# Will this change to a Trainium2 kernel pass its check?

The kernel runs 4 model parts in a row (eva02, gmlpl, whispd, pythia410) on the 8 cores of one Trainium2 chip. It is written with Tile and Bass and kept as a source tree under src/, which a build step joins into one file. The check builds it, runs it in the instruction-level simulator with the race detector on, and compares the outputs with a reference. The source before the change passes.

## The change

~~~diff
--- a/src/eva02/attention.py
+++ b/src/eva02/attention.py
@@ -6,8 +6,9 @@
 from src.eva02 import config as c
 HALF = c.TOKENS // 2
 class Pipeline:
-    def __init__(self, env, p, k, wave, warmers=0):
+    def __init__(self, env, p, k, wave, warmers=0, beside=None):
         self.env, self.nc, self.p, self.k, self.w = env, env.nc, p, k, p.w[wave]
+        self.beside = beside
         self.warmers = warmers
         self.units = [(slot, h) for slot in c.WAVES[wave] for h in range(c.HEADS)]
         self.n = len(self.units)
@@ -91,7 +92,7 @@
                 self.maximum(0)
                 self.exponential(0)
                 self.scores(1)
-                warm(self.env, self.s, self.k, 8)
+                self.beside(self.s) if self.beside else warm(self.env, self.s, self.k, 6)
             if r + 1 < self.n:
                 self.maximum(r + 1)
                 self.exponential(r + 1)
--- a/src/eva02/steps.py
+++ b/src/eva02/steps.py
@@ -7,7 +7,7 @@
 from src.eva02 import ffn, front, own
 def project(env, k, p):
     pairs, a = env.arena.pairs, env.arena
-    w, wb = p.w["a"], p.w["b"]
+    w = p.w["a"]
     with Section(env, "eva_front") as s:
         warm(env, s, k, 12)
         tabs = front.Tables(env, s, p, k)
@@ -18,31 +18,36 @@
         tabs.turn(ready)
         kr = front.Rotation(env, s, p, p.raw[:], p.kk[:], slice(0, c.TOKENS), a.pair(2, front.HALF), p.turnsin[0][:])
         qa = front.Rotation(env, s, p, w.raw[:], w.q[:], slice(0, 256), a.bank(3, 256), p.turnsin[1][:, :256])
-        qb = front.Rotation(env, s, p, wb.raw[:], wb.q[:], slice(256, 640), a.bank(1, 384), p.turnsin[0][:, :384])
         qa.swap(qraw, ready)
         kr.swap(raw, ready)
-        qbraw = front.queries(env, s, p, wb, 0, raw, None)
         kr.cosine(raw, tabs.done, on_pool=True)
         qa.cosine(qraw, tabs.done)
         qa.sine()
         kr.sine()
         qa.add()
         kr.add()
-        vdone = front.values(env, s, p, tabs.copied, ready)
-        qb.swap(qbraw)
-        qb.cosine(qbraw, tabs.done)
-        qb.sine(kr.done)
-        qb.add()
         s.keep(kr.done, p.raw, p.kk)
         s.keep(qa.done, w.raw, w.q)
-        s.keep(qb.done, wb.raw, wb.q)
-        s.keep(s.now("pe"), p.ht, p.wk, p.wq, p.wv, p.rot, k.ident)
-        s.keep(vdone, p.v, pairs[3], pairs[4])
-        s.keep([qb.read, qbraw], pairs[0])
+        s.keep(s.now("pe"), p.ht, p.wk, p.wq, p.rot, k.ident)
+        s.keep(raw, pairs[0])
         s.keep([qa.read, qraw], pairs[1])
         s.keep(kr.read, pairs[2])
-        s.keep(qb.done, *p.turnsin, p.cos, p.sin, p.cols.cols)
-        s.keep(vdone, p.cols.cols, p.bq8)
+        s.keep(tabs.copied, pairs[3])
+        s.keep(ready, pairs[3], pairs[4])
+        s.keep(s.now("dve"), *p.turnsin, p.cos, p.sin, p.cols.cols, p.rot, p.bq8)
+def late_projections(env, s, p, k, pipe):
+    a, wb = env.arena, p.w["b"]
+    vdone = front.values(env, s, p, None, None)
+    qbraw = front.queries(env, s, p, wb, 4, None, None)
+    qb = front.Rotation(env, s, p, wb.raw[:], wb.q[:], slice(256, 640), a.bank(5, 384), p.turnsin[0][:, :384])
+    qb.swap(qbraw)
+    qb.cosine(qbraw, None)
+    qb.sine()
+    qb.add()
+    pipe.mixed[-1], pipe.copied[-2], pipe.copied[-1], s.bank7 = vdone, qbraw, qb.read, vdone
+    s.keep(qb.done, wb.raw, wb.q, p.turnsin[0], p.cos, p.sin)
+    s.keep(s.now("pe"), p.ht, p.wq, p.wv, p.rot)
+    s.keep([vdone, qbraw], p.v, p.bq8)
 def columns(env, k, *sets):
     with Section(env, "columns") as s:
         free = None
--- a/src/schedule.py
+++ b/src/schedule.py
@@ -32,7 +32,8 @@
 TO_DRAM = "R (b a) d -> S b (R a) d"
 def program(env, k, stream, e, g, w, q):
     ea, eb, ga, gb = e.w["a"], e.w["b"], g.w["a"], g.w["b"]
-    pa, pb = Pipeline(env, e, k, "a", 2), Pipeline(env, e, k, "b", 2)
+    pb = Pipeline(env, e, k, "b", 2)
+    pa = Pipeline(env, e, k, "a", 2, lambda s: eva.late_projections(env, s, e, k, pa))
     e.cols2.clear(env)
     w.cols.clear(env)
     eload.first(env, e, stream)
@@ -40,13 +41,13 @@
     eload.second(env, e, stream)
     wload.source(env, w, stream)
     eva.project(env, k, e)
-    eva.columns(env, k, e.cols2, w.cols)
     Source(env, w, k, env.fill)
     eload.third(env, e, stream)
     gload.weights(env, g, stream)
     with meet(env, "a", ea.land[:]) as m:
         eva.attend(env, pa)
         m.scatter(ea.part[:], a=16)
+    eva.columns(env, k, e.cols2, w.cols)
     k.select(env)
     with meet(env, "a", ea.rows[:]) as m:
         eva.attend(env, pb, 3)
~~~

## Review

Nothing has been printed beyond the change itself, which moves the value and second query projections from project into a callback inside the attention pipeline. This read of src/eva02/attention.py is to show how the pipeline uses banks, mixed, copied and the warm slot. Which waits do units 0 and 1 take?

~~~text
$ cat -n src/eva02/attention.py | sed -n '1,80p'
1	from concourse.mybir import AluOpType as Alu
2	from concourse.mybir import ActivationFunctionType as Act
3	from src.common.env import AX
4	from src.common.section import wait
5	from src.common.warm import warm
6	from src.eva02 import config as c
7	HALF = c.TOKENS // 2
8	class Pipeline:
9	    def __init__(self, env, p, k, wave, warmers=0):
10	        self.env, self.nc, self.p, self.k, self.w = env, env.nc, p, k, p.w[wave]
11	        self.warmers = warmers
12	        self.units = [(slot, h) for slot in c.WAVES[wave] for h in range(c.HEADS)]
13	        self.n = len(self.units)
14	        self.round, self.turn, self.pair_of = 0, 0, []
15	    def use(self, s):
16	        self.s = s
17	        self.scored, self.top, self.expd, self.normed, self.turned, self.copied, self.valued = ({} for _ in range(7))
18	        self.mixed, self.freed = {}, [None, None]
19	        return self
20	    def take(self):
21	        pair, self.turn = self.turn % 2, self.turn + 1
22	        return pair, self.freed[pair]
23	    def give(self, pair, tick):
24	        self.freed[pair] = tick
25	    def scores(self, u):
26	        slot, h = self.units[u]
27	        nc, p, rows = self.nc, self.p, slice(64 * h, 64 * h + 64)
28	        pair, free = self.take()
29	        self.pair_of.append(pair)
30	        ps = self.env.arena.pair(pair, HALF)
31	        wait(nc.tensor, free)
32	        for i in range(2):
33	            mm = nc.tensor.matmul(ps[:, i, :], lhsT=self.w.q[rows, u // 2 * 128:(u // 2 + 1) * 128], rhs=p.kk[rows, i * HALF:(i + 1) * HALF], start=True, stop=True)
34	        t = self.scored[u] = self.s.pe(mm)
35	        self.s.keep(t, self.w.q, p.kk, self.env.arena.pairs[pair])
36	    def maximum(self, u):
37	        nc, p, pair = self.nc, self.p, self.pair_of[u]
38	        wait(nc.vector, self.scored.get(u), self.expd.get(u - 2))
39	        t = self.top[u] = self.s.dve(nc.vector.tensor_reduce(out=p.neg[u % 2][:], in_=self.env.arena.pair(pair, HALF), axis=AX.XY, op=Alu.max, negate=True))
40	        self.s.keep(t, p.neg[u % 2], self.env.arena.pairs[pair])
41	    def exponential(self, u):
42	        nc, p, pair, i = self.nc, self.p, self.pair_of[u], u % 2
43	        wait(nc.scalar, self.top.get(u), self.turned.get(u - 2))
44	        t = self.expd[u] = self.s.act(nc.scalar.activation(out=p.p[i][:].rearrange("p (i n) -> p i n", i=2), in_=self.env.arena.pair(pair, HALF), func=Act.Exp, bias=p.neg[i][:], accum_out=p.sum[i][:]))
45	        self.give(pair, t)
46	        self.s.keep(t, p.neg[i], p.p[i], p.sum[i], self.env.arena.pairs[pair])
47	    def normalize(self, u):
48	        nc, p, i = self.nc, self.p, u % 2
49	        wait(nc.vector, self.expd.get(u))
50	        wait(nc.vector, self.s.dve(nc.vector.reciprocal(p.sum[i][:], p.sum[i][:])))
51	        t = self.normed[u] = self.s.dve(nc.vector.tensor_scalar(out=p.p[i][:], in0=p.p[i][:], scalar1=p.sum[i][:], scalar2=None, op0=Alu.mult))
52	        self.s.keep(t, p.p[i], p.sum[i])
53	    def transpose(self, u):
54	        nc, p = self.nc, self.p
55	        pt = self.env.arena.bank16(4 + u % 2, c.TOKENS)
56	        wait(nc.tensor, self.normed.get(u), self.copied.get(u - 2))
57	        for j in range(c.SLOTS):
58	            mm = nc.tensor.transpose(pt[:, j * 128:(j + 1) * 128], p.p[u % 2][:, j * 128:(j + 1) * 128], self.k.ident[:])
59	        t = self.turned[u] = self.s.pe(mm)
60	        self.s.keep(t, p.p[u % 2], self.k.ident, self.env.arena.pairs[2])
61	    def copy(self, u):
62	        nc, p, i = self.nc, self.p, u % 2
63	        pt = self.env.arena.bank16(4 + i, c.TOKENS)
64	        if u % 3 == 0 or self.env.fill.left:
65	            wait(nc.vector, self.turned.get(u), self.valued.get(u - 2))
66	            t = self.s.dve(nc.vector.tensor_copy(p.pt[i][:], pt))
67	        else:
68	            wait(nc.scalar, self.turned.get(u), self.valued.get(u - 2))
69	            t = self.s.act(nc.scalar.copy(p.pt[i][:], pt))
70	        self.copied[u] = t
71	        self.s.keep(t, p.pt[i], self.env.arena.pairs[2])
72	    def values(self, u):
73	        slot, h = self.units[u]
74	        nc, p, rows, w = self.nc, self.p, slice(64 * h, 64 * h + 64), self.w
75	        mix = self.env.arena.bank(6, 128)
76	        wait(nc.tensor, self.copied.get(u), self.mixed.get(u // 2 - 1))
77	        for j in range(c.SLOTS):
78	            mm = nc.tensor.matmul(mix[rows, :], lhsT=p.v[:, j, rows], rhs=p.pt[u % 2][:, j * 128:(j + 1) * 128], start=j == 0, stop=j == c.SLOTS - 1)
79	        t = self.valued[u] = self.s.pe(mm)
80	        self.s.keep(t, p.v, p.pt[u % 2], self.env.arena.pairs[3])
~~~

Lines 53 to 80 of src/eva02/attention.py show that transposes write banks 4 and 5, values write bank 6, and unit 0 looks up copied[-2] and mixed[-1], both set by the new callback. This read of src/eva02/front.py is to show the helper functions. Which banks, engines and waits do values, queries and Rotation use?

~~~text
$ cat -n src/eva02/front.py | sed -n '80,159p'
80	            wait(nc.scalar, turned[kt], tables.free)
81	            ready.append(s.act(nc.scalar.activation(out=p.ht[:, kt, :], in_=ps, func=Act.Identity, scale=g, bias=b)))
82	        else:
83	            wait(nc.vector, turned[kt])
84	            ready.append(s.dve(nc.vector.tensor_scalar(out=p.ht[:, kt, :], in0=ps, scalar1=g, scalar2=b, op0=Alu.mult, op1=Alu.add)))
85	    s.keep(turned[-1], *p.x, *p.xn)
86	    s.keep(ready, p.ga)
87	    return ready
88	def keys_queries(env, s, p, w, ready):
89	    nc, a = env.nc, env.arena
90	    ps, pq = a.pair(0, HALF), a.bank(2, w.n * 128)
91	    t0 = w.slots[0] * 128
92	    for kt in range(c.KT):
93	        wait(nc.tensor, ready[:3], ready[kt])
94	        for h in range(2):
95	            mm = nc.tensor.matmul(ps[:, h, :], lhsT=p.wk[:, kt, :], rhs=p.ht[:, kt, h * HALF:(h + 1) * HALF], start=kt == 0, stop=kt == c.KT - 1)
96	        if kt == c.KT - 1:
97	            t = s.pe(mm)
98	        mm = nc.tensor.matmul(pq, lhsT=p.wq[:, kt, :], rhs=p.ht[:, kt, t0:t0 + w.n * 128], start=kt == 0, stop=kt == c.KT - 1)
99	    wait(nc.scalar, t)
100	    raw = s.act(nc.scalar.activation(out=p.raw[:].rearrange("p (h n) -> p h n", h=2), in_=ps, func=Act.Identity, bias=p.cols("b_k")))
101	    wait(nc.vector, s.pe(mm))
102	    qraw = s.dve(nc.vector.tensor_scalar(out=w.raw[:], in0=pq, scalar1=p.cols("b_q"), scalar2=0.125, op0=Alu.add, op1=Alu.mult))
103	    return raw, qraw
104	class Rotation:
105	    def __init__(self, env, s, p, src, dst, cols, ps, tmp):
106	        self.env, self.s, self.p, self.src, self.dst, self.cols, self.ps, self.tmp = env, s, p, src, dst, cols, ps, tmp
107	        self.two = len(ps.shape) == 3
108	    def view(self, t):
109	        return t.rearrange("p (h n) -> p h n", h=2) if self.two else t
110	    def swap(self, raw, free=None):
111	        nc = self.env.nc
112	        wait(nc.tensor, raw, free)
113	        if self.two:
114	            for h in range(2):
115	                mm = nc.tensor.matmul(self.ps[:, h, :], lhsT=self.p.rot[:], rhs=self.src[:, h * HALF:(h + 1) * HALF], start=True, stop=True)
116	        else:
117	            mm = nc.tensor.matmul(self.ps, lhsT=self.p.rot[:], rhs=self.src, start=True, stop=True)
118	        self.swapped = self.s.pe(mm)
119	    def cosine(self, raw, tables, on_pool=False):
120	        nc = self.env.nc
121	        engine, mark = (nc.gpsimd, self.s.pool) if on_pool else (nc.vector, self.s.dve)
122	        wait(engine, raw, tables)
123	        self.first = mark(engine.tensor_tensor(out=self.dst, in0=self.src, in1=self.p.cos[:, self.cols], op=Alu.mult))
124	    def sine(self, before=None):
125	        nc = self.env.nc
126	        wait(nc.vector, self.swapped, before)
127	        self.read = self.s.dve(nc.vector.tensor_tensor(out=self.view(self.tmp), in0=self.ps, in1=self.view(self.p.sin[:, self.cols]), op=Alu.mult))
128	    def add(self):
129	        wait(self.env.nc.vector, self.first, self.read)
130	        self.done = self.s.dve(self.env.nc.vector.tensor_tensor(out=self.dst, in0=self.dst, in1=self.tmp, op=Alu.add))
131	        return self.done
132	def queries(env, s, p, w, bank, free, ready):
133	    nc = env.nc
134	    t0, n = w.slots[0] * 128, w.n * 128
135	    ps = env.arena.bank(bank, n)
136	    wait(nc.tensor, free, ready)
137	    for kt in range(c.KT):
138	        mm = nc.tensor.matmul(ps, lhsT=p.wq[:, kt, :], rhs=p.ht[:, kt, t0:t0 + n], start=kt == 0, stop=kt == c.KT - 1)
139	    wait(nc.scalar, s.pe(mm))
140	    return s.act(nc.scalar.activation(out=w.raw[:], in_=ps, func=Act.Identity, scale=0.125, bias=p.bq8[:]))
141	def values(env, s, p, free, ready):
142	    nc, a = env.nc, env.arena
143	    wait(nc.tensor, free, ready)
144	    for i in range(c.SLOTS):
145	        ps = a.bank(6 + i // 4, 512)[:, (i % 4) * 128:(i % 4 + 1) * 128]
146	        for kt in range(c.KT):
147	            mm = nc.tensor.matmul(ps, lhsT=p.ht[:, kt, i * 128:(i + 1) * 128], rhs=p.wv[:, kt, :], start=kt == 0, stop=kt == c.KT - 1)
148	        if i == 3:
149	            t = s.pe(mm)
150	    wait(nc.scalar, t)
151	    a1 = s.act(nc.scalar.copy(p.v[:, 0:4, :].rearrange("p i e -> p (i e)"), a.bank(6)))
152	    wait(nc.scalar, s.pe(mm))
153	    return s.act(nc.scalar.copy(p.v[:, 4, :], a.bank(7, 128)))
~~~

The order of sections in src/schedule.py decides which tiles are live across the new callback. This read is of src/schedule.py before the change. What stands between project and attend?

~~~text
$ cat -n src/schedule.py | sed -n '1,80p'
1	from concourse import mybir
2	from concourse.mybir import dt
3	from src.common.constants import Constants
4	from src.common.env import Env
5	from src.common.exchange import SPREAD, STATS, meet
6	from src.common.stream import Stream
7	from src.common.warm import Fill
8	from src.eva02 import config as ec
9	from src.eva02 import load as eload
10	from src.eva02 import steps as eva
11	from src.eva02.attention import Pipeline
12	from src.eva02.pieces import Pieces as EvaPieces
13	from src.eva02.plan import Plan as EvaPlan
14	from src.gmlpl import config as gc
15	from src.gmlpl import load as gload
16	from src.gmlpl import steps as gmlp
17	from src.gmlpl.pieces import Pieces as GmlpPieces
18	from src.gmlpl.plan import Plan as GmlpPlan
19	from src.pythia410 import cache as pcache
20	from src.pythia410 import config as pc
21	from src.pythia410 import load as pload
22	from src.pythia410 import steps as pythia
23	from src.pythia410.plan import Plan as PythiaPlan
24	from src.whispd import config as wc
25	from src.whispd import enter as wenter
26	from src.whispd import load as wload
27	from src.whispd import steps as whisp
28	from src.whispd.plan import Plan as WhispPlan
29	from src.whispd.source import Source
30	ZONES = (("const", 1792), ("front", 43520), ("main", 22528), ("wave_a", 33920), ("wave_b", 44288), ("side", 58496), ("link", 8192))
31	ORDERED = {mybir.EngineType.PE, mybir.EngineType.Activation, mybir.EngineType.DVE, mybir.EngineType.Pool}
32	TO_DRAM = "R (b a) d -> S b (R a) d"
33	def program(env, k, stream, e, g, w, q):
34	    ea, eb, ga, gb = e.w["a"], e.w["b"], g.w["a"], g.w["b"]
35	    pa, pb = Pipeline(env, e, k, "a", 2), Pipeline(env, e, k, "b", 2)
36	    e.cols2.clear(env)
37	    w.cols.clear(env)
38	    eload.first(env, e, stream)
39	    wload.mask(env, w)
40	    eload.second(env, e, stream)
41	    wload.source(env, w, stream)
42	    eva.project(env, k, e)
43	    eva.columns(env, k, e.cols2, w.cols)
44	    Source(env, w, k, env.fill)
45	    eload.third(env, e, stream)
46	    gload.weights(env, g, stream)
47	    with meet(env, "a", ea.land[:]) as m:
48	        eva.attend(env, pa)
49	        m.scatter(ea.part[:], a=16)
50	    k.select(env)
51	    with meet(env, "a", ea.rows[:]) as m:
52	        eva.attend(env, pb, 3)
53	        eva.own_rows(env, k, e, "a", pb)
54	        m.gather(ea.xn[:], SPREAD, a=16)
55	    wload.attention_weights(env, w, stream, after=ea.x1)
56	    with meet(env, "b", eb.land[:]) as m:
57	        eva.attend(env, pb)
58	        m.scatter(eb.part[:], a=16)
59	    with meet(env, "a", ea.st_all[:]) as m:
60	        eva.gate(env, k, e, "a")
61	        m.gather(ea.st_rows[:], STATS)
62	    wload.ffn_weights(env, w, stream, after=ea.ht)
63	    with meet(env, "b", eb.rows[:]) as m:
64	        eva.own_rows(env, k, e, "b", 2)
65	        m.gather(eb.xn[:], SPREAD, a=16)
66	    with meet(env, "a", ea.land[:]) as m:
67	        eva.down(env, k, e, "a")
68	        m.scatter(ea.part[:], a=16)
69	    eva.gate(env, k, e, "b", [0])
70	    with meet(env, "a", ga.rows[:], env.y0[0:2]) as m:
71	        eva.finish(env, k, e, "a", 2)
72	        gmlp.norm_rows(env, g, "a", ea.out)
73	        m.gather(ga.xn[:], SPREAD, a=16)
74	        m.gather(ea.out[:], TO_DRAM, a=16)
75	    eva.gate(env, k, e, "b", [1])
76	    gmlp.ahead(env, k, g)
77	    with meet(env, "a", ga.st_all[:]) as m:
78	        gmlp.project_in(env, k, g, "a", main=False)
79	        m.gather(ga.st_rows[:], STATS)
80	    wenter.residual_rows(env, w)
~~~

Hazards so far: the callback's writes to banks 4 to 7, and the order among DMA loads. The hazard of shared bytes needs the placements. This read takes src/eva02/plan.py. Where do wv, wq, ht and turnsin lie, and which tiles share their bytes?

~~~text
$ cat -n src/eva02/plan.py | sed -n '1,66p'
1	from src.common.arena import F32
2	from src.common.columns import Columns
3	from src.common.norm import NormBuffers, STATS
4	from src.eva02 import config as c
5	class Plan:
6	    def __init__(self, env, k):
7	        a, s = env.arena, env.src
8	        t = a["front"].take
9	        self.x = [t(f"e_x{i}", [128, c.D]) for i in range(c.SLOTS)]
10	        self.xn = [t(f"e_xn{i}", [128, c.D]) for i in range(c.SLOTS)]
11	        self.ht = t("e_ht", [128, c.KT, c.TOKENS])
12	        self.wk, self.wq, self.wv = (t(f"e_w{n}", [128, c.KT, c.COLS]) for n in "kqv")
13	        self.cs = t("e_cs", [128, 2, c.SLOTS, 32])
14	        self.csx = t("e_csx", [128, 2, c.SLOTS, 128])
15	        self.ga16 = t("e_ga16", [128, 2, c.KT])
16	        self.ga = t("e_ga", [128, 2, c.KT], F32)
17	        self.raw = t("e_rawk", [128, c.TOKENS])
18	        self.ln1 = [NormBuffers(a["front"], f"e_ln1_{i}", 128, c.D, k.power) for i in range(c.SLOTS)]
19	        self.turnsin = [t("e_turnsin0", [128, c.TOKENS])]
20	        a["front"].rewind()
21	        self.wgu = t("e_wgu", [128, c.KT, 2, c.FF])
22	        self.wdown = t("e_wdown", [c.FFW, c.FFK, c.D])
23	        t = a["main"].take
24	        self.brow = [None, t("e_brow1", [1, c.D])]
25	        self.bgu = t("e_bgu", [1, 2, c.FF])
26	        self.silu = [t(f"e_silu{i}", [128, c.FF]) for i in range(2)]
27	        vec = [(n, s("eva02_" + n), 128) for n in ("g_m", "b_m")] + [(n, s("eva02_" + n), c.FFW) for n in ("g_hid", "b_hid")]
28	        self.cols2 = Columns(env, a["main"], "e2", 6, vec)
29	        env.main_free = a["main"].at
30	        self.brow[0] = t("e_brow0", [1, c.D])
31	        self.cos = t("e_cos", [128, c.TOKENS])
32	        self.sin = t("e_sin", [128, c.TOKENS])
33	        self.rot = t("e_rot", [128, 128])
34	        self.turnsin.append(t("e_turnsin1", [128, 384]))
35	        self.bq8 = t("e_bq8", [128, 1], F32)
36	        self.kk = t("e_kk", [128, c.TOKENS])
37	        self.v = t("e_v", [128, c.SLOTS, c.COLS])
38	        self.neg = [t(f"e_neg{i}", [128, 1], F32) for i in range(2)]
39	        self.sum = [t(f"e_sum{i}", [128, 1], F32) for i in range(2)]
40	        self.p = [t(f"e_p{i}", [128, c.TOKENS]) for i in range(2)]
41	        self.pt = [t(f"e_pt{i}", [128, c.TOKENS]) for i in range(2)]
42	        self.wo = t("e_wo", [128, c.D])
43	        self.w = {w: Wave(env, a["wave_" + w], k, w) for w in c.WAVES}
44	        self.cols = Columns(env, a["main"], "e", 6, [(n, s("eva02_" + n), 128) for n in ("b_q", "b_k", "b_v")])
45	class Wave:
46	    def __init__(self, env, zone, k, w):
47	        t, n, own = zone.take, len(c.WAVES[w]), c.own_rows(w)
48	        self.name, self.slots, self.own, self.n = w, c.WAVES[w], own, n
49	        self.land = t(f"e_land_{w}", [128, n, c.D])
50	        self.rows = t(f"e_rows_{w}", [128, n, c.D])
51	        self.ht = t(f"e_ht2_{w}", [128, c.KT, n * 128])
52	        self.part = t(f"e_part_{w}", [128, n, c.D])
53	        self.raw = t(f"e_raw_{w}", [128, n * 128])
54	        self.q = t(f"e_q_{w}", [128, n * 128])
55	        self.mixt = t(f"e_mixt_{w}", [128, n * 128])
56	        self.xo = t(f"e_xo_{w}", [own, c.D])
57	        self.x1 = t(f"e_x1_{w}", [own, c.D], F32)
58	        self.xn = t(f"e_xn2_{w}", [own, c.D])
59	        self.ln = NormBuffers(zone, f"e_ln2_{w}", own, c.D, k.power)
60	        self.hid = t(f"e_hid_{w}", [128, n, c.FF])
61	        self.hst = t(f"e_hst_{w}", [128, n, STATS], F32)
62	        self.st_rows = t(f"e_str_{w}", [n * STATS, 128], F32)
63	        self.st_all = t(f"e_sta_{w}", [n * STATS, 8, 128], F32)
64	        self.mv = t(f"e_mv_{w}", [128, n, 2], F32)
65	        self.hidt = t(f"e_hidt_{w}", [c.FFW, c.FFK, n * 128])
66	        self.out = env.arena["link"].take(f"e_out_{w}", [own, c.D])
~~~

Lines 7 to 22 of src/eva02/plan.py rewind the front zone after turnsin0, so wgu and wdown start over at the zone's first byte; ht, wq and wv also lie in front, and the late projections now read them in attend. This read takes src/eva02/config.py for the sizes. Which dimensions give the byte ranges of ht, wq and wv against wgu and wdown?

~~~text
$ cat -n src/eva02/config.py | sed -n '1,22p'
1	ORDER = (1, 2, 3, 4, 0)
2	SLOTS = len(ORDER)
3	TOKENS = 128 * SLOTS
4	D = 1024
5	KT = D // 128
6	HEADS = 2
7	HD = 64
8	COLS = HEADS * HD
9	FF = 336
10	FFK, FFW = 3, 112
11	EPS = 1e-6
12	WAVES = {"a": (0, 1), "b": (2, 3, 4)}
13	ALL8 = ("core_a", "core_b", "hbm")
14	SHARDS = {
15	    "eva02_w_q": (None, ALL8), "eva02_w_k": (None, ALL8), "eva02_w_v": (None, ALL8),
16	    "eva02_b_q": (ALL8,), "eva02_b_k": (ALL8,), "eva02_b_v": (ALL8,),
17	    "eva02_w_o": (ALL8, None),
18	    "eva02_w_gate": (None, ALL8), "eva02_w_up": (None, ALL8), "eva02_b_gate": (ALL8,), "eva02_b_up": (ALL8,),
19	    "eva02_g_hid": (ALL8,), "eva02_b_hid": (ALL8,), "eva02_w_down": (ALL8, None),
20	}
21	def own_rows(wave):
22	    return 16 * len(WAVES[wave])
~~~

With the printed sizes, x and xn take 10240 bytes each, so ht starts at 20480, while wgu (10752 bytes) and wdown (6144 bytes) end at 16896: they miss ht, wq and wv. Other plans may go on in the zone. This read takes src/gmlpl/plan.py, imported at line 18 of src/schedule.py. Which tiles of this plan reach the bytes of ht (20480 to 30720), wq (32768 to 34816) and wv (34816 to 36864)?

~~~text
$ cat -n src/gmlpl/plan.py | sed -n '1,46p'
1	from concourse import bass
2	from src.common.arena import F32
3	from src.common.columns import Columns
4	from src.common.norm import NormBuffers, STATS
5	from src.gmlpl import config as c
6	class Plan:
7	    def __init__(self, env, k):
8	        a, s = env.arena, env.src
9	        t = a["front"].take
10	        env.gmlp_weights = a["front"].at
11	        self.win = t("g_win", [128, c.KT, 2, c.CH])
12	        self.wout = t("g_wout", [128, c.CK, c.D])
13	        self.wpos = t("g_wpos", [128, c.TILES, c.TOKENS])
14	        self.wt = t("g_wt", [128, c.TILES, c.TOKENS])
15	        self.gs = t("g_gs", [128, c.CH])
16	        self.bs = t("g_bs", [128, c.CH])
17	        self.v = [t(f"g_v{i}", [128, c.CH]) for i in range(c.TILES)]
18	        t = a["link"].take
19	        self.bv = t("g_bv", [1, c.CH])
20	        self.bpos = t("g_bpos", [1, c.TOKENS])
21	        self.bout = t("g_bout", [1, c.D])
22	        me = env.rank_on(env.nc.sync)
23	        vec = [(n, s("gmlpl_" + n + "0"), 128) for n in ("g_a", "b_a")]
24	        vec += [("b_u", env.ins["gmlpl_b_in0"][bass.ds(me * c.CH, c.CH)], 128)]
25	        self.cols = Columns(env, a["link"], "g", 6, vec)
26	        for w in c.WAVES:
27	            a["wave_" + w].rewind()
28	        self.w = {w: Wave(env, a["wave_" + w], k, w) for w in c.WAVES}
29	        self.part3 = a["wave_a"].take("g_part3", [96, c.D])
30	class Wave:
31	    def __init__(self, env, zone, k, w):
32	        t, n = zone.take, len(c.WAVES[w])
33	        self.name, self.tiles, self.n = w, c.WAVES[w], n
34	        self.tokens = slice(self.tiles[0] * 128, self.tiles[-1] * 128 + 128)
35	        self.part = t(f"g_part_{w}", [128, n, c.D])
36	        self.xn = t(f"g_xn_{w}", [c.OWN, c.D])
37	        self.out = t(f"g_out_{w}", [c.OWN, c.D])
38	        self.ln = NormBuffers(zone, f"g_ln_{w}", c.OWN, c.D, k.power)
39	        self.rows = t(f"g_rows_{w}", [128, n, c.D])
40	        self.ht = t(f"g_ht_{w}", [128, c.KT, n * 128])
41	        self.land = t(f"g_land_{w}", [128, n, c.D])
42	        self.u = t(f"g_u_{w}", [128, c.CK, n * 128])
43	        self.vst = t(f"g_vst_{w}", [128, n, STATS], F32)
44	        self.st_rows = t(f"g_str_{w}", [n * STATS, 128], F32)
45	        self.st_all = t(f"g_sta_{w}", [n * STATS, 8, 128], F32)
46	        self.mv = t(f"g_mv_{w}", [128, n, 2], F32)
~~~

Lines 9 and 10 of src/gmlpl/plan.py go on in front right behind wdown, at 16896. The plan places win, wout, wpos and wt one after another from there, so their sizes decide the overlap, and the loads of gmlpl decide the time. This look searches src/gmlpl/config.py and the load and step lines. What are CH, CK, TILES and TOKENS?

~~~text
$ grep -rnE '^(CH|CK|TILES|TOKENS|D|KT|HALVES|WAVES|OWN)\b.*=|def |stream.load|g_win|p\.win|\.wout|\.wpos|\.wt\b' src/gmlpl
src/gmlpl/config.py:2:D = 768
src/gmlpl/config.py:3:KT = D // 128
src/gmlpl/config.py:4:CH = 384
src/gmlpl/config.py:5:CK = CH // 128
src/gmlpl/config.py:7:TILES = 4
src/gmlpl/config.py:8:TOKENS = 128 * TILES
src/gmlpl/config.py:10:WAVES = {"a": (0, 1), "b": (2, 3)}
src/gmlpl/config.py:11:OWN = 32
src/gmlpl/output.py:4:def partial(env, s, p, w, tokens, rows, pair, out, ready, free=None):
src/gmlpl/output.py:11:            mm = nc.tensor.matmul(ps[:, h, :], lhsT=w.u[:, m, tokens], rhs=p.wout[:, m, h * 384:(h + 1) * 384], start=m == 0, stop=m == c.CK - 1)
src/gmlpl/output.py:20:    s.keep(t, w.u, p.wout)
src/gmlpl/output.py:22:def own_rows(env, s, p, k, w, x, pair, free=None):
src/gmlpl/project.py:4:def gate_half(env, s, p, k, w, ready, free=None):
src/gmlpl/project.py:13:            mm = nc.tensor.matmul(ps, lhsT=w.ht[:, kt, i * 128:(i + 1) * 128], rhs=p.win[:, kt, 1, :], start=False, stop=kt == c.KT - 1)
src/gmlpl/project.py:20:    s.keep(s.now("pe"), p.bv, k.ones, w.ht, p.win)
src/gmlpl/project.py:22:def main_half(env, s, p, w, banks, free=None):
src/gmlpl/project.py:29:            mm = nc.tensor.matmul(ps, lhsT=p.win[:, kt, 0, m * 128:(m + 1) * 128], rhs=w.ht[:, kt, :], start=kt == 0, stop=kt == c.KT - 1)
src/gmlpl/project.py:33:    s.keep(t, w.ht, p.win)
src/gmlpl/plan.py:7:    def __init__(self, env, k):
src/gmlpl/plan.py:11:        self.win = t("g_win", [128, c.KT, 2, c.CH])
src/gmlpl/plan.py:12:        self.wout = t("g_wout", [128, c.CK, c.D])
src/gmlpl/plan.py:13:        self.wpos = t("g_wpos", [128, c.TILES, c.TOKENS])
src/gmlpl/plan.py:14:        self.wt = t("g_wt", [128, c.TILES, c.TOKENS])
src/gmlpl/plan.py:31:    def __init__(self, env, zone, k, w):
src/gmlpl/steps.py:8:def ahead(env, k, p):
src/gmlpl/steps.py:15:def norm_rows(env, p, wave, x):
src/gmlpl/steps.py:18:def project_in(env, k, p, wave, idle=0, main=True):
src/gmlpl/steps.py:32:def project_main(env, k, p, wave):
src/gmlpl/steps.py:35:def norm_gate(env, k, p, wave):
src/gmlpl/steps.py:41:def mix(env, k, p, wave, idle=0):
src/gmlpl/steps.py:54:def partials(env, k, p, wave):
src/gmlpl/steps.py:60:def finish(env, k, p, wave, x, pair):
src/gmlpl/steps.py:64:def store(env, w):
src/gmlpl/enter.py:3:def norm_own(env, s, w, x, ready=None):
src/gmlpl/pieces.py:6:    def __init__(self, env, p, k, w):
src/gmlpl/pieces.py:8:    def output(self, fill):
src/gmlpl/pieces.py:14:    def mix(self, s, m):
src/gmlpl/pieces.py:21:            mm = nc.tensor.matmul(ps[:, lo - t0:], lhsT=p.v[j][:, m * 128:(m + 1) * 128], rhs=p.wt[:, j, lo:t1], start=False, stop=j == last)
src/gmlpl/pieces.py:25:        s.keep(t, *p.v[:last + 1], p.wt, p.bpos, self.k.ones)
src/gmlpl/pieces.py:28:    def partial(self, s, i, h):
(56 lines in all)
~~~

KT 6, CH 384, CK 3, D 768, TILES 4 and TOKENS 512 put win at 16896 to 26112, wout at 26112 to 30720, wpos at 30720 to 34816 and wt at 34816 to 38912, so win and wout overlap ht, wpos covers wq and wt covers wv. This read takes src/gmlpl/load.py. Which of these does weights write?

~~~text
$ cat -n src/gmlpl/load.py | sed -n '1,15p'
1	from concourse import bass
2	from src.gmlpl import config as c
3	def weights(env, p, stream, after=None):
4	    s, me = env.src, env.rank_on(env.nc.sync)
5	    by_k = lambda ap: ap.rearrange("(k p) n -> p k n", p=128)
6	    win = [(p.win, p.win[:, :, i, :], by_k(s("gmlpl_w_in0")[:, bass.ds(me * c.CH + i * c.INNER, c.CH)])) for i in (1, 0)]
7	    stream.load([(p.wpos, p.wpos[:], s("gmlpl_w_pos0").rearrange("(i p) n -> p i n", p=128))], win, after=after)
8	    rows = [
9	        (p.bv, p.bv[:], env.ins["gmlpl_b_in0"][bass.ds(me * c.CH + c.INNER, c.CH)].unsqueeze(0)),
10	        (p.bpos, p.bpos[:], s("gmlpl_b_pos0").rearrange("a b -> b a")),
11	        (p.bout, p.bout[:], s("gmlpl_b_out0").unsqueeze(0)),
12	        (p.gs, p.gs[:], s("gmlpl_g_s0").partition_broadcast(128)),
13	        (p.bs, p.bs[:], s("gmlpl_b_s0").partition_broadcast(128)),
14	    ]
15	    stream.load(rows, p.cols.loads(), [(p.wout, p.wout[:], s("gmlpl_w_out0").rearrange("(j p) n -> p j n", p=128))])
~~~

Lines 6 to 15 of src/gmlpl/load.py load wpos over wq, win over the ht bytes 20480 to 26112 and wout over 26112 to 30720, at line 46 of src/schedule.py, ahead of attend at line 48; wt is not in that list. This read takes src/common/stream.py. Does load issue the transfers at its own place in program order or defer them?

~~~text
$ cat -n src/common/stream.py | sed -n '1,24p'
1	RING = 12
2	class Stream:
3	    def __init__(self, env, ring=RING):
4	        self.env = env
5	        self.sems = [env.tc.alloc_semaphore(f"load_{i}") for i in range(ring)]
6	        self.next = 0
7	        self.queues = {"sp": env.nc.sync, "act": env.nc.scalar}
8	    def load(self, *groups, queue="sp", after=None):
9	        issue = self.queues[queue]
10	        done = {}
11	        with self.env.tc.tile_critical(name="load", done=done):
12	            if after is not None:
13	                issue.keepalive_nop([issue.lower_ap(after[:])])
14	            for group in groups:
15	                sem = self.sems[self.next % len(self.sems)]
16	                self.next += 1
17	                count = 0
18	                for _, out, src in group:
19	                    issue.dma_start(out=out, in_=src).then_inc(sem, 16)
20	                    count += 16
21	                done[(sem, count)] = list({id(t): t[:] for t, _, _ in group}.values())
22	                if after is not None:
23	                    done[(sem, count)].append(after[:])
24	                    after = None
~~~

Lines 8 to 24 of src/common/stream.py issue each load at its own place in program order and list the tiles in done, so the late projections likely come after wpos, win and wout and then read their bytes. This look searches the libraries for checks of reads against the tensor that last wrote the bytes. Which file and lines name such a check?

~~~text
$ grep -rnE '(reads?|read of).{0,60}(another tensor|other tensor|no longer|stale|clobbered|uninitiali[sz]ed|unwritten|never written|overwritten)|(stale|uninit\w*|unwritten|clobbered)_(read|check)|check_(stale|uninit)' lib/concourse
(library or docs, not printed)
~~~

Line 462 of lib/concourse/bass_interp_rust.pyi says the simulator's read check, on by default, raises on unwritten or foreign bytes. Still open is bank 7. This read takes src/common/warm.py. How do put and warm wait on and set bank7?

~~~text
$ cat -n src/common/warm.py | sed -n '1,27p'
1	from src.common.section import wait
2	BANK = 7
3	def warm(env, s, k, n):
4	    if not n:
5	        return None
6	    from_ident = k.ident[:].unsqueeze(1).to_broadcast([128, 4, 128])
7	    wait(env.nc.tensor, s.bank7)
8	    for _ in range(n):
9	        mm = env.nc.tensor.matmul(env.arena.bank(BANK), lhsT=k.ident[:], rhs=from_ident, start=True, stop=True)
10	    t = s.pe(mm)
11	    s.keep(t, k.ident, *env.arena.homes([BANK]))
12	    return t
13	def prime(env, s, k, func):
14	    s.keep(s.act(env.nc.scalar.activation(out=k.prime[:], in_=k.ones[:, :1], func=func)), k.prime, k.ones)
15	class Fill:
16	    def __init__(self, env):
17	        self.env, self.left = env, []
18	    def add(self, work):
19	        self.left.append(work)
20	    def put(self, s, n=1):
21	        found = bool(self.left)
22	        for _ in range(min(n, len(self.left))):
23	            wait(self.env.nc.tensor, s.bank7)
24	            t = self.left.pop(0)(s)
25	            s.bank7 = [s.bank7, t]
26	            s.keep(t, *self.env.arena.homes([BANK]))
27	        return found
~~~

The read check is named at line 462 of lib/concourse/bass_interp_rust.pyi, but its terms were seen in part. This read takes the lines around it. Does the check treat bytes last written through another tensor's name as an error for SBUF?

~~~text
$ cat -n lib/concourse/bass_interp_rust.pyi | sed -n '448,475p'
(library or docs, not printed)
~~~

Lines 461 to 463 of lib/concourse/bass_interp_rust.pyi describe a switch, on by default, under which a read raises if its bytes are unwritten or were written last by a different tensor. Does the changed kernel stop on the late read of ht or wq?

## Verdict

1. The change moves the value and second query projections from project into attend(pa), so their reads of ht, wv, wq, rot and turnsin0 go from schedule line 42 to line 48; project itself still reads ht, wq, rot and turnsin0.
2. Before, those reads stood ahead of gload.weights (line 46).
3. Weightiest hazard, shared bytes. plan.py and config.py put ht at 20480 to 30720, wq at 32768 to 34816, wv at 34816 to 36864. wgu and wdown end at 16896 and miss them.
4. gmlpl/plan.py goes on there: win 16896 to 26112, wout to 30720, wpos to 34816. gmlpl/load.py writes all three at line 46, and stream.py issues them in place.
5. The late values matmul then reads ht bytes that win and wout wrote; the late query also reads wq under wpos. The simulator's read check, on by default, rejects bytes that another tensor wrote last.
6. Banks: values uses 6 and 7, the query 4, the swap 5. mixed[-1], copied[-2], copied[-1] and bank7 receive their ticks; attention.py lines 56 and 76 and warm.py line 23 wait on them. This hazard is closed.

Forecast: bad read.

## The check

~~~text
tile_stack_eva02_gmlpl_whispd_pythia410.py: 50 modules, 2455 lines
E   concourse.bass_interp.WorkerFailure: Worker process crashed during simulation: 1 (exit code 1), 2 (exit code 1), 3 (exit code 1), 4 (exit code 1), 5 (exit code 1), 6 (exit code 1), 7 (exit code 1), 8 (exit code 1)
E   Worker 1 raised RuntimeError: Attempt to read data for sbuf tensor timed_kernel/e_ht_126 (id: 28) accessed memory that's potentially conflicting with
E     - timed_kernel/g_win_211 (debug: Some(OpDebugInfo(OpDebugInfoData { op_name: None, tensorizer_id: None, filename: Some("tile_stack_eva02_gmlpl_whispd_pythia410.py"), lineno: Some(102), bass_funcname: Some("common_arena__Zone.take"), kernel_name: Some("test_tile_stack_eva02_gmlpl_whispd_pythia410:timed_kernel"), 
E    [len(self.mem_ids) = 256]
E   caused by RuntimeError: in instruction I-753: OpDebugInfo(OpDebugInfoData { op_name: None, tensorizer_id: None, filename: Some("tile_stack_eva02_gmlpl_whispd_pythia410.py"), lineno: Some(1207), bass_funcname: Some("eva02_front__values"), kernel_name: Some("test_tile_stack_eva02_gmlpl_whispd_pythia410:timed_kernel"), 
E   (The other workers' errors are in this exception's `raised`, and on stderr.)
1 failed
~~~

## Finding the cause

The run stops in eva02_front__values, where e_ht finds bytes of g_win, as the placements showed. One possible cure puts gload.weights behind attend(pa). This read takes src/common/exchange.py. What do meet and its with block do around attend, so that the load's new place can be chosen?

~~~text
$ cat -n src/common/exchange.py | sed -n '1,20p'
1	from contextlib import contextmanager
2	from src.common.env import GROUPS
3	SCATTER = "R (S a) b n -> S (R a) b n"
4	SPREAD = "R (b a) n -> S (R a) b n"
5	STATS = "R p f -> S p R f"
6	class Meeting:
7	    def __init__(self, cc, dsts):
8	        self.cc, self.left = cc, list(zip(dsts, cc.sems))
9	    def send(self, src, **word):
10	        dst, sem = self.left.pop(0)
11	        inc = self.cc.remote_dma_broadcast_einops(dst, src, remote_sem=sem, **word)
12	        self.cc.wait_inc(sem, inc, acquire=[dst])
13	    def gather(self, src, pattern, **sizes):
14	        self.send(src, repeat=pattern, sizes=sizes or None)
15	    def scatter(self, src, pattern=SCATTER, **sizes):
16	        self.send(src, rearrange=pattern, sizes=sizes)
17	@contextmanager
18	def meet(env, stream, *dsts):
19	    with env.tc.collective(replica_groups=GROUPS, shared_outs=list(dsts), sems=len(dsts), stream=stream) as cc:
20	        yield Meeting(cc, dsts)
~~~

The columns section now stands behind attend(pa), so the tiles that its transpose reads have to keep their bytes until then. This read takes src/common/columns.py. From which tiles do turn and clear read and write, and how are they placed?

~~~text
$ cat -n src/common/columns.py | sed -n '1,36p'
1	from src.common.arena import BF16, F32
2	from src.common.section import wait
3	class Columns:
4	    def __init__(self, env, zone, prefix, bank, vectors):
5	        self.first, n, self.widths = {}, 0, {}
6	        for name, ap, width in vectors:
7	            self.first[name], self.widths[name] = n, width
8	            n += ap.shape[0] // width
9	        assert n <= 128
10	        self.rows = zone.take(f"{prefix}_rows", [n, 128], BF16)
11	        self.cols = zone.take(f"{prefix}_cols", [128, n], F32)
12	        self.n, self.bank, self.vectors = n, bank, vectors
13	    def clear(self, env):
14	        env.nc.vector.memset(self.rows[:], 0.0)
15	    def loads(self):
16	        out = []
17	        for name, ap, width in self.vectors:
18	            k, at = ap.shape[0] // width, self.first[name]
19	            out.append((self.rows, self.rows[at:at + k, :width], ap.rearrange("(k w) -> k w", w=width)))
20	        return out
21	    def turn_pe(self, env, ident, s):
22	        t = s.pe(env.nc.tensor.transpose(env.arena.bank16(self.bank, self.n), self.rows[:], ident[:self.n, :self.n]))
23	        s.keep(t, ident, self.rows)
24	        return t
25	    def turn_dve(self, env, s, turned):
26	        wait(env.nc.vector, turned)
27	        t = s.dve(env.nc.vector.tensor_copy(self.cols[:], env.arena.bank16(self.bank, self.n)))
28	        s.keep(t, self.cols)
29	        return t
30	    def turn(self, env, ident, s):
31	        return self.turn_dve(env, s, self.turn_pe(env, ident, s))
32	    def block(self, name, n):
33	        return self.cols[:, self.first[name]:self.first[name] + n]
34	    def __call__(self, name, j=0, rows=None):
35	        at = self.first[name] + j
36	        return self.cols[:rows or self.widths[name], at:at + 1]
~~~

The late projections read cos, sin, rot and bq8 in zone main, behind main_free, where the whispd plan rewinds at its line 44. This read takes src/whispd/plan.py. Which of its tiles lie on those bytes, and which zones hold memt, ckt and cv?

~~~text
$ cat -n src/whispd/plan.py | sed -n '1,62p'
1	from src.common.arena import F32
2	from src.common.columns import Columns
3	from src.common.norm import NormBuffers
4	from src.whispd import config as c
5	class Plan:
6	    def __init__(self, env, k):
7	        a, s = env.arena, env.src
8	        t = a["side"].take
9	        self.wckv = t("w_wckv", [128, c.KT, 2, c.COLS])
10	        self.wqkv = t("w_wqkv", [128, c.KT, 3, c.COLS])
11	        env.whisp_kept = a["side"].at
12	        self.wcq = t("w_wcq", [128, c.KT, c.COLS])
13	        self.wup = t("w_wup", [128, c.KT, c.FF])
14	        self.wdown = t("w_wdown", [128, c.FK, c.D])
15	        self.ckt = [t(f"w_ckt{g}", [n, c.SRC]) for g, (_, n) in enumerate(c.GROUPS)]
16	        self.cv = t("w_cv", [128, c.ST, c.COLS])
17	        self.bv = t("w_bv", [1, 2, c.COLS])
18	        self.brow = [t(f"w_brow{i}", [1, c.D]) for i in range(3)]
19	        self.mask = t("w_mask", [c.T, c.T])
20	        self.pay = t("w_pay", [c.T, c.PAY], F32)
21	        at = a["side"].at
22	        self.pd = t("w_pd", [c.T, c.D])
23	        self.y2own = t("w_y2own", [c.OWN, c.D])
24	        a["side"].rewind(at)
25	        self.hi = t("w_hi", [c.T, c.D])
26	        self.lo = t("w_lo", [c.T, c.D])
27	        at = env.whisp_outputs = a["side"].at
28	        self.mem = t("w_mem", [128, c.ST, c.D])
29	        self.memt = t("w_memt", [128, c.KT, c.SRC])
30	        end = a["side"].at
31	        a["side"].rewind(at)
32	        self.wo = t("w_wo", [128, c.KT, c.D])
33	        self.wco = t("w_wco", [128, c.KT, c.D])
34	        assert a["side"].at == end
35	        self.hid = t("w_hid", [128, c.FK, c.T])
36	        self.land = t("w_land", [c.T, 1, c.D])
37	        vec = [(n, s("whispd_" + n), 128) for n in ("g_a", "b_a", "g_c", "b_c", "g_m", "b_m", "b_up")]
38	        for n in ("b_q", "b_k", "b_cq", "b_ck"):
39	            vec += [(f"{n}{g}", env.ins["whispd_" + n][x:x + m], m) for g, (x, m) in enumerate(c.GROUPS)]
40	        self.cols = Columns(env, a["side"], "w", 6, vec)
41	        self.tokens(env, k)
42	    def tokens(self, env, k):
43	        zone = env.arena["main"]
44	        zone.rewind(env.main_free)
45	        t = zone.take
46	        at = zone.at
47	        self.mix = t("w_mix", [c.HALF, c.COLS])
48	        zone.rewind(at)
49	        self.pays = t("w_pays", [c.OWN, 8, c.PAY], F32)
50	        zone.rewind(at)
51	        self.x0 = t("w_x0", [c.OWN, c.D])
52	        self.y1 = t("w_y1", [c.OWN, c.D])
53	        self.xn2 = t("w_xn2", [c.OWN, c.D])
54	        at = zone.at
55	        self.y = t("w_y", [c.T, c.D])
56	        env.whisp_y = at, zone.at
57	        zone.rewind(at)
58	        self.xb = t("w_xb", [c.T, c.D])
59	        self.xn = t("w_xn", [c.T, c.D])
60	        self.ln = [NormBuffers(zone, f"w_ln{i}", n, c.D, k.power) for i, n in enumerate((c.T, c.T, c.OWN))]
61	        self.ht = t("w_ht", [128, c.KT, c.T])
62	        self.q = [t(f"w_q{g}", [n, c.T]) for g, (_, n) in enumerate(c.GROUPS)]
~~~

Moving gload.weights requires that no reader of its tiles stands between its old and new place. This look searches src/schedule.py for the gmlp steps and pieces. At which lines are the gmlp tiles first used?

~~~text
$ grep -rnE 'gmlp|gload|GmlpPieces|EvaPieces|fill|g\.cols|eva\.columns|late_proj' src/schedule.py
12:from src.eva02.pieces import Pieces as EvaPieces
14:from src.gmlpl import config as gc
15:from src.gmlpl import load as gload
16:from src.gmlpl import steps as gmlp
17:from src.gmlpl.pieces import Pieces as GmlpPieces
18:from src.gmlpl.plan import Plan as GmlpPlan
36:    pa = Pipeline(env, e, k, "a", 2, lambda s: eva.late_projections(env, s, e, k, pa))
44:    Source(env, w, k, env.fill)
46:    gload.weights(env, g, stream)
50:    eva.columns(env, k, e.cols2, w.cols)
73:        gmlp.norm_rows(env, g, "a", ea.out)
77:    gmlp.ahead(env, k, g)
79:        gmlp.project_in(env, k, g, "a", main=False)
83:    gmlp.project_main(env, k, g, "a")
88:        gmlp.mix(env, k, g, "a")
90:        gmlp.partials(env, k, g, "a")
95:    eva.pieces(env, len(env.fill.left))
97:    gmlp.finish(env, k, g, "a", ea.out, 1)
103:    gmlp.store(env, ga)
105:    EvaPieces(env, e, k, eb).down(env.fill)
113:        eva.pieces(env, len(env.fill.left))
122:    eva.columns(env, k, q.cols)
126:        gmlp.norm_rows(env, g, "b", eb.out)
132:        gmlp.project_in(env, k, g, "b", main=False)
138:    gmlp.project_main(env, k, g, "b")
139:    gmlp.norm_gate(env, k, g, "b")
142:    GmlpPieces(env, g, k, gb).output(env.fill)
148:        eva.pieces(env, len(env.fill.left))
156:        gmlp.finish(env, k, g, "b", eb.out, 1)
158:    gmlp.store(env, gb)
167:        stream, env.fill = Stream(env), Fill(env)
~~~

The printed files show columns reading tiles in zones main and side, away from front, and the first gmlp step in src/schedule.py after line 46 stands at line 73. This patch moves gload.weights behind attend(pa), ahead of columns. Does the check then pass, or does another read or order fail?

The message says that the matmul in eva02_front__values read e_ht bytes last written through g_win. src/eva02/plan.py puts ht at 20480 to 30720 of zone front; src/gmlpl/plan.py puts win at 16896 to 26112, wout up to 30720 and wpos from 30720 to 34816, over wq. gload.weights at line 46 of src/schedule.py loads these tiles. The change moved front.values and front.queries out of project (line 43) into late_projections, which the lambda at line 36 runs inside attend(pa) at line 48. In program order the loads thus stand between project and the late matmuls, and the read of e_ht found foreign bytes.

~~~diff
--- a/src/schedule.py
+++ b/src/schedule.py
@@ -43,10 +43,10 @@
     eva.project(env, k, e)
     Source(env, w, k, env.fill)
     eload.third(env, e, stream)
-    gload.weights(env, g, stream)
     with meet(env, "a", ea.land[:]) as m:
         eva.attend(env, pa)
         m.scatter(ea.part[:], a=16)
+    gload.weights(env, g, stream)
     eva.columns(env, k, e.cols2, w.cols)
     k.select(env)
     with meet(env, "a", ea.rows[:]) as m:
~~~

The check likely passes: the loads of wpos, win and wout then stand behind the late reads of ht and wq in program order, wgu and wdown end at 16896 below ht, and the first gmlp step stands well behind the new place.

~~~text
tile_stack_eva02_gmlpl_whispd_pythia410.py: 50 modules, 2455 lines
Relative error of output 0 in the simulator: 5.331e-03
Relative error of output 1 in the simulator: 6.437e-03
Relative error of output 2 in the simulator: 7.844e-03
Relative error of output 3 in the simulator: 8.276e-03
1 passed
~~~

The fix was run again with one part left out at a time (lines of the changed kernel):
- src/schedule.py:46: needed; without it: E   concourse.bass_interp.WorkerFailure: Worker process crashed during simulation: 1 (exit code 1), 2 (exit code 1), 3 (exit code 1), 4 (exit code 1), 5 (exit code 1), 6 (exit code 1), 7 (exit code 1)
- src/schedule.py:50: needed; without it: E   concourse.bass_interp.WorkerFailure: Worker process crashed during simulation: 1 (exit code 1), 2 (exit code 1), 3 (exit code 1), 4 (exit code 1), 5 (exit code 1), 7 (exit code 1), 8 (exit code 1)

## Why

In src/eva02/plan.py ht occupies bytes 20480 to 30720 of zone front; in src/gmlpl/plan.py win occupies 16896 to 26112 of the same zone. The change moved front.values and the query projection of wave b from project into attend(pa), while gload.weights, which loads win, stayed recorded between the two. The run on the changed kernel stopped in eva02_front__values, where a read of e_ht met bytes of g_win. Recording gload.weights after attend(pa) passed. The error names ht and win; wout over ht and wpos over wq follow from the placements, and the runs do not isolate them.

In these runs, the late front.values failed with gload.weights recorded before it, while the original order and the repaired one, both with that load recorded after front.values and the query projection of wave b, passed.

Read before the verdict: src/eva02/attention.py:1-80, src/eva02/front.py:80-159, src/schedule.py:1-80, src/eva02/plan.py:1-66, src/eva02/config.py:1-22, src/gmlpl/plan.py:1-46, src/gmlpl/load.py:1-15, src/common/stream.py:1-24, src/common/warm.py:1-27, lib/concourse/bass_interp_rust.pyi:448-475.
